# Will this change to a Trainium2 kernel pass its check?

The kernel runs 3 model parts in a row (internvit, dcn, santa) on the 8 cores of one Trainium2 chip. It is written with Tile and Bass and kept as a source tree under src/, which a build step joins into one file. The check builds it, runs it in the instruction-level simulator with the race detector on, and compares the outputs with a reference. The source before the change passes.

## The change

~~~diff
--- a/src/internvit/ln1.py
+++ b/src/internvit/ln1.py
@@ -2,6 +2,7 @@
 from src.internvit import config as cfg
 from src.common.types import ACT, ALU, LOG_EXP, P
 DVE_COPIES = (3, 6)
+EARLY = 4
 def statistics(k, v):
     nc, ins, c = k.nc, k.ins, k.c
     with k.flows.section("vit_statistics") as f:
@@ -12,6 +13,9 @@
         f.finish(e, v.pk0, v.vrow)
         for b, n in enumerate("qkv"):
             f.finish(f.load(f.sp, k.sems.w[b], v.wraw[:, b], ins[cfg.N + "w_" + n].rearrange("(k p) c -> p k c", p=P)), v.wraw)
+        v.loaded = [x_load(k, f, v, b) for b in range(EARLY)]
+        for b in range(EARLY):
+            f.finish(v.loaded[b], v.xs)
         for i in range(2):
             own = f.load(f.sp, k.sems.own[1], v.xo[64 * i : 64 * i + 64, :], ins[cfg.N + "x"][bass.ds(k.spid * cfg.OWN + cfg.HALF * i, cfg.OWN), :])
         f.finish(own, v.xo)
@@ -36,11 +40,13 @@
     p = f.dve.tick(nc.vector.memset(v.ka[64:128, :, :], 0.0))
     f.dve.wait(p)
     f.finish(f.dve.tick(nc.vector.memset(v.ka[64:65, :, :], 1.0)), v.ka)
+def x_load(k, f, v, b):
+    return f.load(f.sp, k.sems.x[b], v.xs[:, b, :], k.ins[cfg.N + "x"][b * P : (b + 1) * P, :])
 def xs_loads(k, f, v):
     f.dve.tick(k.nc.vector.tensor_copy(v.mrs[:], v.mrall[:]))
     there = (f.dve.sem, f.dve.n, f.dve.section)
     f.sp.wait(there)
-    v.loaded = [f.load(f.sp, k.sems.x[b], v.xs[:, b, :], k.ins[cfg.N + "x"][b * P : (b + 1) * P, :]) for b in range(8)]
+    v.loaded += [x_load(k, f, v, b) for b in range(EARLY, 8)]
     f.dve.wait(there)
 class Norm1:
     def __init__(self, k, f, v, banks):
--- a/src/internvit/mlp.py
+++ b/src/internvit/mlp.py
@@ -1,13 +1,14 @@
 from src.internvit import config as cfg
 from src.internvit.feed import Up, down
 from src.internvit.norm2 import Half
+from src.common.pe import warm
 from src.common.types import ALU, GELU, wide
 def first(k, v, m):
     nc, pp = k.nc, k.arena.pp
     with k.flows.section("vit_mlp_a") as f:
         b = Half(k, f, v, m, "B", pp[3][:, 1, 0:128], f.pool)
         o = b.project(pp[3][:, 0, :].rearrange("p (k q) -> p k q", k=8))
-        k.stream.issue(f, "sd2", o)
+        k.stream.issue(f, "sd1", o)
         f.finish(o, v.gotB, k.stream.slot("wo0"), k.stream.slot("wo1"))
         b.residual()
         up = Up(k, f, m, "A")
@@ -42,13 +43,14 @@
         f.pool.wait(up.done[3])
         f.finish(f.pool.tick(k.nc.gpsimd.memset(flag[:], 1.0)), flag)
         d = down(k, f, m, pp[3], up.out, range(8))
+        warm(k, pp[2][:, 0, :], 20)
+        f.end(pp[2], k.c.ones, lanes=("pe",))
         f.finish(d, m.hid, pp[3], *(k.stream.slot(f"down{j}") for j in range(2)))
         f.finish(up.done[3], m.hB, *(k.stream.slot(f"up{j}") for j in range(4)))
         f.finish(up.out[3], k.late.cols, pp[0], pp[1])
 def second_down(k, m):
     with k.flows.section("vit_down_b") as f:
         done = down(k, f, m, k.arena.pp[3], None, range(8, 16))
-        k.stream.issue(f, "sd3", done)
         share(k, f, m, "B", k.arena.pp[3], done, None, 2)
 def share(k, f, m, h, pair, done, carried, first):
     nc = k.nc
--- a/src/santa/down.py
+++ b/src/santa/down.py
@@ -18,20 +18,17 @@
         if core >= 6:
             f.finish(free[n], part)
     return z, (free[14], free[15])
-def reduce(k, s, d):
-    nc, pp = k.nc, k.arena.pp
-    with k.flows.section("santa_reduce") as f:
+def reduce(k, s, d, i):
+    nc, pp, got = k.nc, k.arena.pp, (s.got0, s.got1)[i]
+    with k.flows.section(f"santa_reduce{i}") as f:
         for b, (n, y2) in enumerate(((128, s.y2a), (64, s.y2b))):
-            t, bank = slice(b * P, b * P + n), pp[b]
-            for i, got in enumerate((s.got0, s.got1)):
-                o = bank[:n, i, 0:P]
-                for r in range(8):
-                    nc.tensor.matmul(o, got[:, r, t], k.c.ident[:], start=r == 0, stop=False)
-                ins = nc.tensor.matmul(o, d.y1T[:, i, t], k.c.ident[:], start=False, stop=True)
-            z = f.pe.tick(ins)
+            t, o = slice(b * P, b * P + n), pp[i][:n, b, 0:P]
+            for r in range(8):
+                nc.tensor.matmul(o, got[:, r, t], k.c.ident[:], start=r == 0, stop=False)
+            z = f.pe.tick(nc.tensor.matmul(o, d.y1T[:, i, t], k.c.ident[:], start=False, stop=True))
             f.dve.wait(z)
-            m = f.dve.tick(nc.vector.tensor_add(y2[:n, :].rearrange("p (i c) -> p i c", i=2), bank[:n, :, 0:P], s.bd[:n, :].rearrange("p (i c) -> p i c", i=2)))
-            f.finish(m, y2, bank)
-        f.finish(m, s.bd)
-        f.finish(z, s.got0, s.got1, d.y1T, k.c.ident)
+            m = f.dve.tick(nc.vector.tensor_add(y2[:n, i, :], o, s.bd[:n, i * P : (i + 1) * P]))
+            f.finish(m, y2)
+        f.finish(m, s.bd, pp[i])
+        f.finish(z, got, d.y1T, k.c.ident)
 
--- a/src/santa/mlp.py
+++ b/src/santa/mlp.py
@@ -6,11 +6,12 @@
     with k.flows.section("santa_mlp") as f:
         rows = spread(k, f, s, pp[2])
         warm(k, pp[3][:, 1, :], 16)
-        norm = Norm(k, f, s, rows)
+        norm = Norm(k, f, s, rows, pp[2])
         hid = up(k, f, s, norm, [pp[i // 2][:, i % 2, :].rearrange("p (m q) -> p m q", m=2) for i in range(4)])
-        f.sp.wait(norm.h[3])
+        k.stream.issue(f, "sd3", norm.h[1])
+        f.pe.wait(norm.last)
         z, last = down(k, f, s, hid, [pp[2 + i // 2][:, i % 2, :] for i in range(4)])
-        f.finish(hid[-1], pp[0], pp[1], s.tt, s.mr, s.mv, s.rs, s.yall, s.st3all, k.tail.cols, k.c.eps5, k.c.ones)
+        f.finish(hid[-1], pp[0], pp[1], s.tt, s.mv, s.rs, s.yall, s.st3all, k.tail.cols, k.c.eps5, k.c.ones)
         f.finish(last[0], pp[2], pp[3])
         f.finish(last[1], pp[2], pp[3])
         f.finish(z, s.hid, s.h, k.c.identf, *(k.stream.slot(f"s{n}{j}") for n in "ud" for j in range(4)))
--- a/src/santa/plan.py
+++ b/src/santa/plan.py
@@ -2,8 +2,8 @@
 PLACES = {
     "part0": ([8, 192], BF16, 51200),
     "part1": ([8, 192], BF16, 54272),
-    "y2a": ([256], BF16, 57344),
-    "y2b": ([256], BF16, 57856),
+    "y2a": ([2, 128], BF16, 57344),
+    "y2b": ([2, 128], BF16, 57856),
     "bd": ([256], BF16, 72640),
 }
 OVER_UP = {
@@ -13,7 +13,6 @@
     "st3all": ([8, 3, 6], F32, 12288),
     "tt": ([4, 192], F32, 16384),
     "h": ([16, 192], BF16, 19456),
-    "mr": ([2, 192], F32, 25600),
     "hid": ([8, 192], BF16, 27136),
     "mv": ([3, 2], F32, 30208),
     "rs": ([3], F32, 30240),
@@ -21,5 +20,5 @@
 ROWS_Y0A = {"y0a": ([4, 1024], BF16, 0)}
 ROWS_Y0B = {"every0": ([8, 512], BF16, 0)}
 ROWS_Y1 = {"every1": ([8, 4, 256], BF16, 0)}
-ROWS_Y2 = {"every2": ([8, 256], BF16, 0), "every3": ([8, 256], BF16, 4096)}
+ROWS_Y2 = {f"every2{h}{i}": ([8, 128], BF16, 2048 * (2 * i + "ab".index(h))) for i in range(2) for h in "ab"}
 
--- a/src/santa/up.py
+++ b/src/santa/up.py
@@ -15,19 +15,17 @@
         for b in range(3):
             col = s.mv[:, b, 0:1] if i == 0 else s.rs[:, b : b + 1]
             ins = nc.tensor.matmul(bank[:, i, 64 * b : 64 * b + 64], col.broadcast_to([P, P]), c.identf[:, 1::2], start=b == 0, stop=b == 2, skip_group_check=True)
-    m = f.pe.tick(ins)
-    f.dve.wait(m)
-    return f.dve.tick(nc.vector.tensor_copy(s.mr[:], bank[:, :, 0:192]))
+    return f.pe.tick(ins)
 class Norm:
-    def __init__(self, k, f, s, spread):
-        self.k, self.f, self.s, self.spread, self.h = k, f, s, spread, {}
+    def __init__(self, k, f, s, spread, rows):
+        self.k, self.f, self.s, self.spread, self.rows, self.h = k, f, s, spread, rows, {}
     def block(self, j):
         k, f, s, nc = self.k, self.f, self.s, self.k.nc
         t = s.tt[:, j % 4, :]
         f.dve.wait(self.spread, self.h.get(j - 4))
-        m = f.dve.tick(nc.vector.tensor_tensor(t, s.yall[:, j // 2, j % 2, :], s.mr[:, 0, :], ALU.subtract))
+        m = f.dve.tick(nc.vector.tensor_tensor(t, s.yall[:, j // 2, j % 2, :], self.rows[:, 0, 0:192], ALU.subtract))
         f.dve.wait(m)
-        m = f.dve.tick(nc.vector.tensor_tensor(t, t, s.mr[:, 1, :], ALU.mult))
+        m = self.last = f.dve.tick(nc.vector.tensor_tensor(t, t, self.rows[:, 1, 0:192], ALU.mult))
         f.act.wait(m)
         self.h[j] = f.act.tick(nc.scalar.activation(s.h[:, j, :], t, ACT.Identity, bias=k.tail.col(cfg.N + "b_m", j), scale=k.tail.col(cfg.N + "g_m", j)))
 def up(k, f, s, norm, banks):
--- a/src/schedule.py
+++ b/src/schedule.py
@@ -31,7 +31,7 @@
     k.tail = Pack(k, dcn.COLUMNS + santa.COLUMNS, d.pk2, d.cols2)
     k.pid, k.spid = k.nc.vector.partition_id(), k.nc.sync.partition_id()
     return v, m, d, s
-def store(k, s, i):
+def store(k, s, i, part=0):
     o = k.outs[i]
     rows = lambda out, in_: k.nc.sync.dma_start(out=out, in_=in_, cond=k.spid == 0)
     if i == 0:
@@ -42,10 +42,10 @@
         for b in range(4):
             rows(o.rearrange("(b p) (r c) -> b p r c", p=P, r=8)[b], s.every1[:, :, b, :])
     else:
-        rows(o[0:P, :].rearrange("p (r c) -> p r c", r=8), s.every2[:])
-        rows(o[P:192, :].rearrange("p (r c) -> p r c", r=8), s.every3[0:64])
+        for h, a, n in (("a", 0, P), ("b", P, 64)):
+            rows(o[a : a + n, :].rearrange("p (r m c) -> m p r c", r=8, m=2)[part], getattr(s, f"every2{h}{part}")[0:n])
 def arrivals(v, m, d, s):
-    return [v.mrall, v.gotA, v.gotB, *(getattr(m, n + h) for n in "hg" for h in "AB"), d.yT, d.flags, d.x1allA, d.d2gotA, d.x1allB, d.d2gotB, d.stallA, d.stallB, d.h2allA, d.h2allB, s.st3all, s.yall, s.every0, s.every1, s.got0, s.got1, s.every2, s.every3]
+    return [v.mrall, v.gotA, v.gotB, *(getattr(m, n + h) for n in "hg" for h in "AB"), d.yT, d.flags, d.x1allA, d.d2gotA, d.x1allB, d.d2gotB, d.stallA, d.stallB, d.h2allA, d.h2allB, s.st3all, s.yall, s.every0, s.every1, s.got0, s.got1, *(getattr(s, f"every2{h}{i}") for i in range(2) for h in "ab")]
 def pair(line, out, mine):
     line.landed(line.to_sibling(out, mine), out)
 def run(k):
@@ -73,12 +73,12 @@
             line.landed(line.swap(getattr(d, "d2got" + h)[:], getattr(d, "d2p" + h)[:], "R p s c -> s p R c"), getattr(d, "d2got" + h)[:])
         vmlp.second_down(k, m)
         pair(line, m.gB[:], m.sB[:])
-        vmlp.total(k, m, "B")
         cross1.run(k, d)
         for h in "AB":
             for n, pattern in (("stall", "R p b c -> S p R b c"), ("h2all", "R p c -> S p R c")):
                 t, src = getattr(d, n + h), getattr(d, n[:2] + h)
                 line.landed(line.gather(t[:], src[:], pattern), t[:])
+        vmlp.total(k, m, "B")
         finish.run(k, d, m, s)
         line.landed(line.gather(s.st3all[:], d.st3[:], "R p b c -> S p R b c"), s.st3all[:])
         line.landed(line.gather(s.yall[:], d.y1T[:], "R p m t -> S p R m t"), s.yall[:])
@@ -87,10 +87,12 @@
         smlp.run(k, s)
         store(k, s, 0)
         store(k, s, 1)
-        line.landed(line.swap(s.got0[:], s.part0[:], "R p s t -> s p R t"), s.got0[:])
-        line.landed(line.swap(s.got1[:], s.part1[:], "R p s t -> s p R t"), s.got1[:])
-        reduce(k, s, d)
-        line.to_first(lambda r: s.every2[:, r], s.y2a[:], s.every2)
-        line.to_first(lambda r: s.every3[0:64, r], s.y2b[0:64], s.every3)
-        store(k, s, 2)
+        for i, (got, part) in enumerate(((s.got0, s.part0), (s.got1, s.part1))):
+            line.landed(line.swap(got[:], part[:], "R p s t -> s p R t"), got[:])
+            reduce(k, s, d, i)
+            for h, n, y2 in (("a", P, s.y2a), ("b", 64, s.y2b)):
+                every = getattr(s, f"every2{h}{i}")
+                line.to_first(lambda r: every[0:n, r], y2[0:n, i], every)
+        for i in range(2):
+            store(k, s, 2, i)
 
~~~

## Review

The diff moves loads in ln1.py, stream issues in mlp.py, splits santa reduce, drops the mr copy and adds warm. This first look asks which files src/ holds, so that the memory, semaphore and queue code can be followed.

~~~text
$ wc -l src/*
    1 src/NAME
  206 src/build.py
   35 src/common/arena.py
   23 src/common/consts.py
   46 src/common/exchange.py
   49 src/common/flow.py
   17 src/common/kernel.py
   22 src/common/norm.py
   30 src/common/params.py
    4 src/common/pe.py
   29 src/common/stream.py
    9 src/common/types.py
    8 src/dcn/config.py
   76 src/dcn/cross0.py
   43 src/dcn/cross1.py
   65 src/dcn/finish.py
   51 src/dcn/plan.py
   22 src/dcn/rows.py
   21 src/dcn/weights.py
   87 src/internvit/attend.py
   18 src/internvit/config.py
   63 src/internvit/enter.py
   31 src/internvit/feed.py
   44 src/internvit/half_b.py
   63 src/internvit/ln1.py
   68 src/internvit/mlp.py
   50 src/internvit/norm2.py
   59 src/internvit/plan.py
   59 src/internvit/qkv.py
   23 src/main.py
    8 src/santa/config.py
   36 src/santa/down.py
   16 src/santa/mlp.py
   24 src/santa/plan.py
   54 src/santa/up.py
   95 src/schedule.py
 1555 total
~~~

The listing shows 1555 lines, with src/schedule.py holding the order. This look asks in what order the sections and exchanges stand in src/schedule.py up to line 80, and where semaphores are set up.

~~~text
$ cat -n src/schedule.py | sed -n '1,80p'
1	from types import SimpleNamespace
2	from src.common import consts
3	from src.common.params import Pack
4	from src.common.types import BF16, P
5	from src.dcn import config as dcn
6	from src.dcn import cross0, cross1, finish, weights
7	from src.dcn import plan as dplan
8	from src.internvit import config as vit
9	from src.internvit import enter, half_b, ln1
10	from src.internvit import mlp as vmlp
11	from src.internvit import plan as vplan
12	from src.internvit.attend import Attend
13	from src.santa import config as santa
14	from src.santa import mlp as smlp
15	from src.santa import plan as splan
16	from src.santa.down import reduce
17	def setup(k):
18	    sem, ins = k.tc.alloc_semaphore, k.ins
19	    k.sems = SimpleNamespace(x=[sem(f"x{i}") for i in range(8)], own=[sem(f"own{i}") for i in range(2)], w=[sem(f"w{i}") for i in range(3)], early=sem("early"), late=sem("late"), tail=sem("tail"))
20	    consts.make(k)
21	    k.stream.plan(vit.loads(ins) + dcn.loads(ins) + santa.loads(ins), [*range(19), 0, 1, 6])
22	    place, over = k.arena.place, k.arena.over_slots
23	    v, m, d, s = place("vit", vplan.ENTER), place("mlp", vplan.MLP), place("dcn", dplan.PLACES), place("santa", splan.PLACES)
24	    more = [(d, place("dcn2", dplan.LATER)), (d, over("dcn3", dplan.OVER_UP, 2, 4)), (d, over("dcn4", dplan.OVER_C0, 10))]
25	    more += [(s, over("santa2", splan.OVER_UP, 2, 4)), (s, over("rows0", splan.ROWS_Y0A, 11)), (s, over("rows1", splan.ROWS_Y0B, 7))]
26	    more += [(s, over("rows2", splan.ROWS_Y1, 8, 2)), (s, over("rows3", splan.ROWS_Y2, 10))]
27	    for layer, tensors in more:
28	        vars(layer).update(vars(tensors))
29	    k.early = Pack(k, vit.EARLY, v.pk0, v.cols0, v.cols0b)
30	    k.late = Pack(k, vit.LATE, v.pk1, v.cols1, v.cols1b)
31	    k.tail = Pack(k, dcn.COLUMNS + santa.COLUMNS, d.pk2, d.cols2)
32	    k.pid, k.spid = k.nc.vector.partition_id(), k.nc.sync.partition_id()
33	    return v, m, d, s
34	def store(k, s, i):
35	    o = k.outs[i]
36	    rows = lambda out, in_: k.nc.sync.dma_start(out=out, in_=in_, cond=k.spid == 0)
37	    if i == 0:
38	        rows(o[0:512, :].rearrange("(b p) c -> p b c", p=P), s.y0a[:])
39	        for h in range(2):
40	            rows(o[512:1024, 512 * h : 512 * h + 512].rearrange("(r q) c -> q r c", r=8), s.every0[64 * h : 64 * h + 64])
41	    elif i == 1:
42	        for b in range(4):
43	            rows(o.rearrange("(b p) (r c) -> b p r c", p=P, r=8)[b], s.every1[:, :, b, :])
44	    else:
45	        rows(o[0:P, :].rearrange("p (r c) -> p r c", r=8), s.every2[:])
46	        rows(o[P:192, :].rearrange("p (r c) -> p r c", r=8), s.every3[0:64])
47	def arrivals(v, m, d, s):
48	    return [v.mrall, v.gotA, v.gotB, *(getattr(m, n + h) for n in "hg" for h in "AB"), d.yT, d.flags, d.x1allA, d.d2gotA, d.x1allB, d.d2gotB, d.stallA, d.stallB, d.h2allA, d.h2allB, s.st3all, s.yall, s.every0, s.every1, s.got0, s.got1, s.every2, s.every3]
49	def pair(line, out, mine):
50	    line.landed(line.to_sibling(out, mine), out)
51	def run(k):
52	    v, m, d, s = setup(k)
53	    pp, tiles = k.arena.pp, arrivals(v, m, d, s)
54	    att = Attend(k, v, (pp[0], pp[3]), [pp[2][:, i, :] for i in range(2)], [pp[1][:, i, :] for i in range(2)])
55	    with k.x.line(len(tiles), [t[tuple(slice(None) for _ in t.shape)] for t in tiles]) as line:
56	        ln1.statistics(k, v)
57	        line.landed(line.gather(v.mrall[:], v.mr[:], "R p c -> S p R c"), v.mrall[:])
58	        enter.run(k, v, att)
59	        line.landed(enter.to_owners(line, v.mixa, v.gotA), v.gotA[:])
60	        half_b.run(k, v, m, att)
61	        line.landed(enter.to_owners(line, v.mixb, v.gotB), v.gotB[:])
62	        pair(line, m.hA[:, 1], m.hA[:, 0])
63	        vmlp.first(k, v, m)
64	        pair(line, m.hB[:, 1], m.hB[:, 0])
65	        pair(line, m.gA[:], m.sA[:])
66	        vmlp.total(k, m, "A")
67	        line.landed(line.gather(d.yT[:], m.y0A[:], "R p k j -> S p R k j"), d.yT[:])
68	        vmlp.second_up(k, m, lambda f: weights.load_rows(k, f, d, (s.bd, santa.N + "b_down")), lambda f: weights.fold(k, f), d.flag)
69	        line.meet(d.flags, d.flag)
70	        cross0.run(k, d)
71	        for h in "AB":
72	            line.landed(line.gather(getattr(d, "x1all" + h)[:], getattr(d, "x1h" + h)[:], "R p m c -> S p R m c"), getattr(d, "x1all" + h)[:])
73	            line.landed(line.swap(getattr(d, "d2got" + h)[:], getattr(d, "d2p" + h)[:], "R p s c -> s p R c"), getattr(d, "d2got" + h)[:])
74	        vmlp.second_down(k, m)
75	        pair(line, m.gB[:], m.sB[:])
76	        vmlp.total(k, m, "B")
77	        cross1.run(k, d)
78	        for h in "AB":
79	            for n, pattern in (("stall", "R p b c -> S p R b c"), ("h2all", "R p c -> S p R c")):
80	                t, src = getattr(d, n + h), getattr(d, n[:2] + h)
~~~

The listing names src/common/flow.py with 49 lines. This look asks how load, tick, wait, finish and end work and how sections scope semaphores.

~~~text
$ cat -n src/common/flow.py | sed -n '1,49p'
1	from contextlib import contextmanager
2	ENGINES = ("pe", "act", "dve", "pool", "sp")
3	SETS = 3
4	class Lane:
5	    def __init__(self, eng, sem, section):
6	        self.eng, self.sem, self.section, self.n, self.seen = eng, sem, section, 0, {}
7	    def tick(self, ins):
8	        ins.then_inc(self.sem, 1)
9	        self.n += 1
10	        return (self.sem, self.n, self.section)
11	    def wait(self, *marks):
12	        for mark in marks:
13	            if mark is not None and mark[2] == self.section and self.seen.get(id(mark[0]), 0) < mark[1]:
14	                self.seen[id(mark[0])] = mark[1]
15	                self.eng.wait_ge(mark[0], mark[1])
16	class Flow:
17	    def __init__(self, done, lanes, section):
18	        self.done, self.lanes, self.section, self.loads = done, lanes, section, {}
19	        for name, lane in lanes.items():
20	            setattr(self, name, lane)
21	    def load(self, lane, sem, out, in_):
22	        lane.eng.dma_start(out=out, in_=in_).then_inc(sem, 16)
23	        self.loads[sem] = self.loads.get(sem, 0) + 16
24	        return (sem, self.loads[sem], self.section)
25	    def finish(self, mark, *tensors):
26	        self.done.setdefault(mark[:2], []).extend(t[:] for t in tensors)
27	    def end(self, *tensors, lanes=ENGINES):
28	        for name in lanes:
29	            if self.lanes[name].n:
30	                self.finish((self.lanes[name].sem, self.lanes[name].n), *tensors)
31	class Flows:
32	    def __init__(self, tc):
33	        nc = tc.nc
34	        self.tc, self.count = tc, 0
35	        self.engines = dict(pe=nc.tensor, act=nc.scalar, dve=nc.vector, pool=nc.gpsimd, sp=nc.sync)
36	        self.sems = [{e: tc.alloc_semaphore(f"{e}{i}") for e in ENGINES} for i in range(SETS)]
37	    @contextmanager
38	    def section(self, name):
39	        sems = self.sems[self.count % SETS]
40	        self.count += 1
41	        done = {}
42	        flow = Flow(done, {e: Lane(self.engines[e], sems[e], self.count) for e in ENGINES}, self.count)
43	        with self.tc.tile_critical(name=name, done=done):
44	            yield flow
45	            for lane in flow.lanes.values():
46	                if lane.n:
47	                    done.setdefault((lane.sem, lane.n), [])
48	            for sem, n in flow.loads.items():
49	                done.setdefault((sem, n), [])
~~~

The listing names src/common/stream.py with 29 lines. This look asks how issue moves weights and what waits it makes.

~~~text
$ cat -n src/common/stream.py | sed -n '1,29p'
1	class Stream:
2	    def __init__(self, tc, arena):
3	        self.arena = arena
4	        self.sems = [tc.alloc_semaphore(f"slot_{i}") for i in range(len(arena.ring))]
5	        self.keys, self.loads, self.slots, self.marks = [], {}, {}, {}
6	        self.next = 0
7	    def plan(self, loads, slots):
8	        for (key, parts), slot in zip(loads, slots, strict=True):
9	            self.keys.append(key)
10	            self.loads[key], self.slots[key] = parts, slot
11	    def slot(self, key):
12	        return self.arena.ring[self.slots[key]]
13	    def view(self, key, part=0):
14	        at = 0
15	        for i, (_, (a, b)) in enumerate(self.loads[key]):
16	            if i == part:
17	                return self.slot(key)[:, at : at + a * b].rearrange("p (a b) -> p a b", a=a)
18	            at += a * b
19	    def issue(self, flow, upto, credit=None):
20	        flow.sp.wait(credit)
21	        last = self.keys.index(upto)
22	        while self.next <= last:
23	            key = self.keys[self.next]
24	            for part, (src, _) in enumerate(self.loads[key]):
25	                self.marks[key] = flow.load(flow.sp, self.sems[self.slots[key]], self.view(key, part), src)
26	            flow.finish(self.marks[key], self.slot(key))
27	            self.next += 1
28	    def ready(self, lane, key):
29	        lane.wait(self.marks[key])
~~~

flow.py rotates three semaphore sets and lane waits skip marks of other sections; stream.py loads all keys up to the named one on sp. The earlier lines show sections with a done map and no lines that state its rule. This look asks which pages in docs/ explain critical sections and done.

~~~text
$ grep -rnE 'critical|done=|shared_outs' docs
(library or docs, not printed)
~~~

The changed calls reach santa/up.py, where Norm and spread stand. This look asks how mr was made and who waits on spread.

~~~text
$ cat -n src/santa/up.py | sed -n '1,54p'
1	from src.santa import config as cfg
2	from src.common.types import ACT, ALU, GELU, P
3	def spread(k, f, s, bank):
4	    nc, c = k.nc, k.c
5	    for b in range(3):
6	        ins = nc.vector.bn_aggr(s.mv[:, b, :], s.st3all[:, :, b, :])
7	    m = f.dve.tick(ins)
8	    f.act.wait(m)
9	    r = f.act.tick(nc.scalar.activation(s.rs[:], s.mv[:, :, 1], ACT.Ln, bias=c.eps5[:]))
10	    f.act.wait(r)
11	    r = f.act.tick(nc.scalar.activation(s.rs[:], s.rs[:], ACT.Exp, scale=-0.5))
12	    nc.scalar.preload_act_table_set(GELU)
13	    f.pe.wait(m, r)
14	    for i in range(2):
15	        for b in range(3):
16	            col = s.mv[:, b, 0:1] if i == 0 else s.rs[:, b : b + 1]
17	            ins = nc.tensor.matmul(bank[:, i, 64 * b : 64 * b + 64], col.broadcast_to([P, P]), c.identf[:, 1::2], start=b == 0, stop=b == 2, skip_group_check=True)
18	    m = f.pe.tick(ins)
19	    f.dve.wait(m)
20	    return f.dve.tick(nc.vector.tensor_copy(s.mr[:], bank[:, :, 0:192]))
21	class Norm:
22	    def __init__(self, k, f, s, spread):
23	        self.k, self.f, self.s, self.spread, self.h = k, f, s, spread, {}
24	    def block(self, j):
25	        k, f, s, nc = self.k, self.f, self.s, self.k.nc
26	        t = s.tt[:, j % 4, :]
27	        f.dve.wait(self.spread, self.h.get(j - 4))
28	        m = f.dve.tick(nc.vector.tensor_tensor(t, s.yall[:, j // 2, j % 2, :], s.mr[:, 0, :], ALU.subtract))
29	        f.dve.wait(m)
30	        m = f.dve.tick(nc.vector.tensor_tensor(t, t, s.mr[:, 1, :], ALU.mult))
31	        f.act.wait(m)
32	        self.h[j] = f.act.tick(nc.scalar.activation(s.h[:, j, :], t, ACT.Identity, bias=k.tail.col(cfg.N + "b_m", j), scale=k.tail.col(cfg.N + "g_m", j)))
33	def up(k, f, s, norm, banks):
34	    nc = k.nc
35	    w = [k.stream.view(f"su{j}") for j in range(4)]
36	    def mul(m, j):
37	        return nc.tensor.matmul(banks[m // 2][:, m % 2, 0:192], w[j // 4][:, j % 4, m * P : (m + 1) * P], s.h[:, j, :], start=j == 0 and m % 2 == 0, stop=j == 15, skip_group_check=True)
38	    for j in range(12):
39	        norm.block(j)
40	        f.pe.wait(norm.h[j])
41	        for m in range(8):
42	            mul(m, j)
43	    for j in range(12, 16):
44	        norm.block(j)
45	    out = []
46	    for bank in range(4):
47	        for m in (2 * bank, 2 * bank + 1):
48	            for j in range(12, 16):
49	                f.pe.wait(norm.h[j])
50	                ins = mul(m, j)
51	        f.act.wait(f.pe.tick(ins))
52	        for m in (2 * bank, 2 * bank + 1):
53	            out.append(f.act.tick(nc.scalar.activation(s.hid[:, m, :], banks[bank][:, m % 2, 0:192], ACT.Gelu_apprx_tanh, bias=k.tail.col(cfg.N + "b_up", m))))
54	    return out
~~~

The changed calls reach santa/down.py, where down and reduce stand. This look asks which marks and parts down uses and what it returns.

~~~text
$ cat -n src/santa/down.py | sed -n '1,36p'
1	from src.common.types import P
2	def down(k, f, s, hid, banks):
3	    nc, free, marks = k.nc, {}, {}
4	    w = [k.stream.view(f"sd{j}") for j in range(4)]
5	    for n in range(16):
6	        i, core = n // 8, n % 8
7	        m, bank = 2 * core + i, banks[n % 4][:, 0:192]
8	        f.pe.wait(free.get(n - 4))
9	        for j in range(8):
10	            f.pe.wait(hid[j])
11	            ins = nc.tensor.matmul(bank, w[j // 2][:, j % 2, m * P : (m + 1) * P], s.hid[:, j, :], start=j == 0, stop=j == 7)
12	        z = f.pe.tick(ins)
13	        part = (s.part0, s.part1)[i]
14	        lane = (f.dve, f.act)[n % 2]
15	        lane.wait(z)
16	        copy = nc.vector.tensor_copy if n % 2 == 0 else nc.scalar.copy
17	        free[n] = lane.tick(copy(part[:, core, :], bank))
18	        if core >= 6:
19	            f.finish(free[n], part)
20	    return z, (free[14], free[15])
21	def reduce(k, s, d):
22	    nc, pp = k.nc, k.arena.pp
23	    with k.flows.section("santa_reduce") as f:
24	        for b, (n, y2) in enumerate(((128, s.y2a), (64, s.y2b))):
25	            t, bank = slice(b * P, b * P + n), pp[b]
26	            for i, got in enumerate((s.got0, s.got1)):
27	                o = bank[:n, i, 0:P]
28	                for r in range(8):
29	                    nc.tensor.matmul(o, got[:, r, t], k.c.ident[:], start=r == 0, stop=False)
30	                ins = nc.tensor.matmul(o, d.y1T[:, i, t], k.c.ident[:], start=False, stop=True)
31	            z = f.pe.tick(ins)
32	            f.dve.wait(z)
33	            m = f.dve.tick(nc.vector.tensor_add(y2[:n, :].rearrange("p (i c) -> p i c", i=2), bank[:n, :, 0:P], s.bd[:n, :].rearrange("p (i c) -> p i c", i=2)))
34	            f.finish(m, y2, bank)
35	        f.finish(m, s.bd)
36	        f.finish(z, s.got0, s.got1, d.y1T, k.c.ident)
~~~

The lines of santa/down.py show that down takes the sd views with waits on free[n-4] and hid[j] and without a wait on a stream mark. This look asks where in src/ stream.issue, stream.ready and marks stand, to see whether sd2 and sd3 get a wait.

~~~text
$ grep -rnE 'issue\(|ready\(|\.marks|stream\.(view|slot)' src
src/internvit/norm2.py:15:        w = [k.stream.view("wo0"), k.stream.view("wo1")]
src/internvit/feed.py:10:        w = [k.stream.view(f"up{g // 2 * 2 + i}") for i in range(2)]
src/internvit/feed.py:26:        w = k.stream.view(f"down{j // 4}")
src/internvit/mlp.py:10:        k.stream.issue(f, "sd2", o)
src/internvit/mlp.py:11:        f.finish(o, v.gotB, k.stream.slot("wo0"), k.stream.slot("wo1"))
src/internvit/mlp.py:26:        f.finish(up.done[3], m.hA, *(k.stream.slot(f"up{j}") for j in range(4)))
src/internvit/mlp.py:45:        f.finish(d, m.hid, pp[3], *(k.stream.slot(f"down{j}") for j in range(2)))
src/internvit/mlp.py:46:        f.finish(up.done[3], m.hB, *(k.stream.slot(f"up{j}") for j in range(4)))
src/internvit/mlp.py:51:        k.stream.issue(f, "sd3", done)
src/internvit/mlp.py:64:    f.finish(done, m.hid, *(k.stream.slot(f"down{j}") for j in range(first, 4)))
src/internvit/half_b.py:38:        f.finish(o, k.stream.slot("wo0"), k.stream.slot("wo1"))
src/internvit/enter.py:11:        k.stream.issue(f, "su0")
src/dcn/cross0.py:22:        m = product(k, f, self.z[0], k.stream.view("c0"), self.rhs, 8)
src/dcn/cross0.py:33:        m = product(k, f, self.z[1], k.stream.view("d1"), self.rhs, 8)
src/dcn/cross0.py:40:        w = k.stream.view("d23", 0)
src/dcn/cross0.py:75:        f.finish(b.hidden, d.yT, k.stream.slot("c0"), k.stream.slot("d1"))
src/dcn/cross0.py:76:        f.finish(b.shared, k.stream.slot("d23"), k.c.ident)
src/dcn/finish.py:35:        w3 = k.stream.view("d23", 1)
src/dcn/finish.py:62:        f.finish(z, d.h2allA, d.h2allB, k.stream.slot("d23"))
src/dcn/weights.py:6:        w = k.stream.view(key)
src/dcn/weights.py:7:        k.stream.ready(f.dve, key)
src/dcn/weights.py:9:        f.finish(m, k.stream.slot(key))
src/dcn/cross1.py:11:            z = product(k, f, z1, k.stream.view("c1"), lambda j: x1all[:, j // 2, j % 2, :], 16)
src/dcn/cross1.py:43:        f.finish(z, k.stream.slot("c1"))
src/common/stream.py:5:        self.keys, self.loads, self.slots, self.marks = [], {}, {}, {}
src/common/stream.py:19:    def issue(self, flow, upto, credit=None):
src/common/stream.py:25:                self.marks[key] = flow.load(flow.sp, self.sems[self.slots[key]], self.view(key, part), src)
src/common/stream.py:26:            flow.finish(self.marks[key], self.slot(key))
src/common/stream.py:28:    def ready(self, lane, key):
src/common/stream.py:29:        lane.wait(self.marks[key])
src/santa/down.py:4:    w = [k.stream.view(f"sd{j}") for j in range(4)]
src/santa/mlp.py:16:        f.finish(z, s.hid, s.h, k.c.identf, *(k.stream.slot(f"s{n}{j}") for n in "ud" for j in range(4)))
src/santa/up.py:35:    w = [k.stream.view(f"su{j}") for j in range(4)]
~~~

The same lines leave the santa section itself unseen. This look asks what santa/mlp.py does between norm, up and down, and which marks it finishes on the ring slots.

~~~text
$ cat -n src/santa/mlp.py | sed -n '1,16p'
1	from src.santa.down import down
2	from src.santa.up import Norm, spread, up
3	from src.common.pe import warm
4	def run(k, s):
5	    nc, pp = k.nc, k.arena.pp
6	    with k.flows.section("santa_mlp") as f:
7	        rows = spread(k, f, s, pp[2])
8	        warm(k, pp[3][:, 1, :], 16)
9	        norm = Norm(k, f, s, rows)
10	        hid = up(k, f, s, norm, [pp[i // 2][:, i % 2, :].rearrange("p (m q) -> p m q", m=2) for i in range(4)])
11	        f.sp.wait(norm.h[3])
12	        z, last = down(k, f, s, hid, [pp[2 + i // 2][:, i % 2, :] for i in range(4)])
13	        f.finish(hid[-1], pp[0], pp[1], s.tt, s.mr, s.mv, s.rs, s.yall, s.st3all, k.tail.cols, k.c.eps5, k.c.ones)
14	        f.finish(last[0], pp[2], pp[3])
15	        f.finish(last[1], pp[2], pp[3])
16	        f.finish(z, s.hid, s.h, k.c.identf, *(k.stream.slot(f"s{n}{j}") for n in "ud" for j in range(4)))
~~~

The grep in docs pointed to programming-models/02-tile.md lines 118 to 160 for critical sections and done. This look asks what Tile orders inside a body and at the entry of a section with done.

~~~text
$ cat -n docs/trainium-docs/programming-models/02-tile.md | sed -n '116,166p'
(library or docs, not printed)
~~~

The santa section holds spread, warm, up, a lone sp wait and down; ready is called in weights.py alone. Docs line 118 says that Tile puts no waits between a body's own instructions; by line 153, with done=, an instruction in the body is made to wait for earlier work on its tensors. The plan in schedule.py maps 22 keys to range(19), 0, 1 and 6. This look asks in which order the santa keys stand in src/santa/config.py, so that the slots of sd0 to sd3 are known.

~~~text
$ cat -n src/santa/config.py | sed -n '1,8p'
1	N = "santa_"
2	EPS = 1e-5
3	T = 192
4	COLUMNS = [N + n for n in ("g_m", "b_m", "b_up")]
5	def loads(ins):
6	    rows = lambda n: ins[N + n].rearrange("(k p) c -> p k c", p=128)
7	    out = [(f"su{j}", [(rows("w_up")[:, 4 * j : 4 * j + 4, :], (4, 1024))]) for j in range(4)]
8	    return out + [(f"sd{j}", [(rows("w_down")[:, 2 * j : 2 * j + 2, :], (2, 2048))]) for j in range(4)]
~~~

For sd2 and sd3 no stream.ready call was found.

## Verdict

1. The change cuts the issue in vit_mlp_a to sd1, drops the sd3 issue in vit_down_b, and issues sd2 and sd3 inside santa_mlp after norm.h[1]. Config order and schedule.py line 21 put sd2 in slot 1 and sd3 in slot 6.
2. Before, these loads belonged to earlier sections; Tile made PE wait at slot_1 and slot_6 through stream.py line 26.
3. Now load and reader share one body. Tile puts no waits between a body's own instructions. santa/down.py lines 8 to 11 wait for free and hid alone; stream.ready stands only in weights.py line 7 over all of src/. The norm.h[1] credit delays the DMA and does not hold PE. PE reads slots 1 and 6 unordered with the DMA writes: this should fire.
4. Dropped mr: pp[2] holds the rows, and PE waits for norm.last before down.

Forecast: data race.

## The check

~~~text
tile_stack_internvit_dcn_santa.py: 34 modules, 1389 lines
E   concourse.bass_interp.WorkerRaceCondition: Worker process crashed during simulation: 1 (exit code 1), 2 (exit code 1), 3 (exit code 1), 4 (exit code 1), 5 (exit code 1), 6 (exit code 1), 7 (exit code 1), 8 (exit code 1)
E   Worker 1 raised bass_rust.RaceCondition: Single-core race (core 0)
E   READ(timed_kernel/ring1_95) without proper synchronization with prior op WRITE(timed_kernel/ring1_95) that updates slot_1 to 32, but this READ only waited on slot_1 >= 16. The prior op is SDMA packets on HWDGE queue of SP (qSPDynamicHW) engines 0,1,2,3,4,5,6,7,8,9,10,11,12,13,14,15 (#48 on engine 0).
E   Prior Instruction I-3441 :  SP DMACopy wait:S[collective_2_88]>=16 out=[dt.bfloat16@timed_kernel/ring1_95_set:[[4096, 128], [2048, 2], [1, 2048]]] in=[dt.bfloat16@santa_w_down_set+1048576:[[2048, 128], [262144, 2], [1, 2048]]] queue=qSPDynamicHW mode=Copy oob_is_err=True cce_op=AluOpType.bypass single_packet=False ant_dge_precooked=True  update:S[slot_1]+=16 layer=timed_kernel
E   Current Instruction I-3453 :  PE Matmult wait:S[act0]>=47 out=[dt.float32@pp2_set:[[1024, 128], [1, 192]]] in=[dt.bfloat16@timed_kernel/santa2_hid_239_set+768:[[1536, 128], [1, 192]], dt.bfloat16@timed_kernel/ring1_95_set:[[4096, 128], [1, 128]]] start_tensor_calc=False stop_tensor_calc=False tile_size=(128, 128) tile_position=(0, 0)  layer=timed_kernel
E   Prior WRITE AP: PhysicalAccessPattern(ap=[[4096, 128], [2048, 2], [1, 2048]], offset=0, dtype=dt.bfloat16, dynamic_ap_info=None, memref='timed_kernel/ring1_95', memsetref='timed_kernel/ring1_95_set', shape_register=None, bass_ap=None)
E   Current READ AP: PhysicalAccessPattern(ap=[[4096, 128], [1, 128]], offset=0, dtype=dt.bfloat16, dynamic_ap_info=None, memref='timed_kernel/ring1_95', memsetref='timed_kernel/ring1_95_set', shape_register=None, bass_ap=None)
E   Shadow view of prior WRITE:1596
E   Shadow view of current READ:530
E   Prior Instruction Traceback:
E     File "test_sim_stack_internvit_dcn_santa.py", line 1161, in test_tile_stack_internvit_dcn_santa
E       _rtest()
E     File "test_sim_stack_internvit_dcn_santa.py", line 867, in test_tile_stack_internvit_dcn_santa
E       _ret = tile_stack_internvit_dcn_santa_kernel(tc, ins, outs)
E     File "src/main.py:23, in tile_stack_internvit_dcn_santa_kernel
E       schedule__run(k)
E     File "src/schedule.py:87, in schedule__run
E       santa_mlp__run(k, s)
E     File "src/santa/mlp.py:11, in santa_mlp__run
E       k.stream.issue(f, "sd3", norm.h[1])
E     File "src/common/stream.py:25, in issue
E       self.marks[key] = flow.load(flow.sp, self.sems[self.slots[key]], self.view(key, part), src)
E     File "src/common/flow.py:22, in load
E       lane.eng.dma_start(out=out, in_=in_).then_inc(sem, 16)
E   Current Instruction Traceback:
E     File "test_sim_stack_internvit_dcn_santa.py", line 1161, in test_tile_stack_internvit_dcn_santa
E       _rtest()
E     File "test_sim_stack_internvit_dcn_santa.py", line 867, in test_tile_stack_internvit_dcn_santa
E       _ret = tile_stack_internvit_dcn_santa_kernel(tc, ins, outs)
E     File "src/main.py:23, in tile_stack_internvit_dcn_santa_kernel
E       schedule__run(k)
E     File "src/schedule.py:87, in schedule__run
E       santa_mlp__run(k, s)
E     File "src/santa/mlp.py:13, in santa_mlp__run
E       z, last = santa_down__down(k, f, s, hid, [pp[2 + i // 2][:, i % 2, :] for i in range(4)])
E     File "src/santa/down.py:11, in santa_down__down
E       ins = nc.tensor.matmul(bank, w[j // 2][:, j % 2, m * common_types__P : (m + 1) * common_types__P], s.hid[:, j, :], start=j == 0, stop=j == 7)
E   caused by RuntimeError: in instruction I-3453: OpDebugInfo(OpDebugInfoData { op_name: None, tensorizer_id: None, filename: Some("tile_stack_internvit_dcn_santa.py"), lineno: Some(343), bass_funcname: Some("santa_down__down"), kernel_name: Some("test_tile_stack_internvit_dcn_santa:timed_kernel"), 
E   (The other workers' errors are in this exception's `raised`, and on stderr.)
1 failed
~~~

## Finding the cause

The run reported the race: I-3453, a PE matmul at src/santa/down.py line 11, reads ring1 having waited for slot_1 >= 16, while the DMA of stream.py line 25 brings slot_1 to 32. The question now is whether a PE wait on the stream marks clears the check.

The race detector names READ ring1 by the PE matmul of src/santa/down.py line 11 against WRITE ring1 by the SP DMA issued at src/santa/mlp.py line 11. Slot_1 was at 16 after wo1 and reaches 32 with sd2; PE had waited only for 16. The change cut the issue in vit_mlp_a from sd2 to sd1, dropped the sd3 issue in vit_down_b and placed both loads in santa_mlp, the section that also reads them. Tile puts no waits between a body's own instructions, and down waits for free and hid without stream.ready. The credit norm.h[1] holds the DMA, not PE. The sd3 load into slot 6 has the same gap. For sd0 and sd1, loaded in earlier sections, Lane.wait skips the mark and Tile keeps the order.

~~~diff
--- a/src/santa/down.py
+++ b/src/santa/down.py
@@ -8,6 +8,7 @@
         f.pe.wait(free.get(n - 4))
         for j in range(8):
             f.pe.wait(hid[j])
+            k.stream.ready(f.pe, f"sd{j // 2}")
             ins = nc.tensor.matmul(bank, w[j // 2][:, j % 2, m * P : (m + 1) * P], s.hid[:, j, :], start=j == 0, stop=j == 7)
         z = f.pe.tick(ins)
         part = (s.part0, s.part1)[i]
~~~

The kernel likely passes: PE waits for 16 more on slot_1 before the first sd2 matmul and on slot 6's semaphore before the first sd3 matmul, both counted from the section's entry. The remaining risk is an ordering fault later in the run, in the split reduce and its sends.

~~~text
tile_stack_internvit_dcn_santa.py: 34 modules, 1390 lines
Relative error of output 0 in the simulator: 2.823e-03
Relative error of output 1 in the simulator: 4.592e-03
Relative error of output 2 in the simulator: 5.191e-03
1 passed
~~~

## Why

The change moved the loads of sd2 and sd3 into santa_mlp, the section in which down in src/santa/down.py reads them, while PE in down waited for free and hid and not for the stream marks. The run raised RaceCondition: a PE matmul read ring1 having waited for slot_1 >= 16, while the SP DMA issued at src/santa/mlp.py line 11 brings slot_1 to 32. Adding one stream.ready line on PE before the matmul in down made the check pass. That line covers sd2 and sd3 together and the message names ring1, so the runs do not isolate the gap at sd3 in slot 6. Here sd2 loaded in a section before the reading one held, loaded in the reading section without a PE wait on its mark failed, and with that wait held.

Read before the verdict: src/schedule.py:1-80, src/common/flow.py:1-49, src/common/stream.py:1-29, src/santa/up.py:1-54, src/santa/down.py:1-36, src/santa/mlp.py:1-16, docs/trainium-docs/programming-models/02-tile.md:116-166, src/santa/config.py:1-8.
